# Will this change to a Trainium2 kernel pass its check?

The kernel runs 3 model parts in a row (eva02, sana, gemma270) on the 8 cores of one Trainium2 chip. It is written with Tile and Bass and kept as a source tree under src/, which a build step joins into one file. The check builds it, runs it in the instruction-level simulator with the race detector on, and compares the outputs with a reference. The source before the change passes.

## The change

~~~diff
--- a/src/eva02/attention.py
+++ b/src/eva02/attention.py
@@ -38,23 +38,27 @@
     mx.unit(3, 0, 0)
     warm(7, 3)
     mx.unit(3, 1, 1)
-    warm(7, 4)
+    warm(7, 8)
     mx.read[3] = [pr.read["val", 0]]
     s.pe.wait(*pr.turned[Q, 1])
     mx.prepare(0)
     rows = mx.rows(0, 6)
     mix.open(0, mx.read[0] + mx.read[1])
-    warm(7, 3)
+    warm(7, 2)
     s.pe.wait(*pr.read["val", 1])
     def between(r):
+        if r == 1:
+            warm(4, 4)
         mx.unit(4 + r // 2, r % 2, 3)
     end = mix.chunk(0, 2, rows, between)
     mx.prepare(1)
+    s.pe.wait(*mix.s_read[0][0])
+    warm(0, 6)
     rows = mx.rows(1, 6)
     mix.open(1, [])
-    warm(7, 3)
+    warm(7, 2)
     mix.divide(0, 2, end, on_act=False)
-    end = mix.chunk(1, 3, rows, between=lambda r: warm(7, 2) if r < 2 else None)
+    end = mix.chunk(1, 3, rows, between=lambda r: warm(7, 4) if r == 1 else None)
     for i in range(2):
         s.hold(*mix.s_read[i][0], env.arena.pairs[i])
     mix.divide(1, 3, end, on_act=True)
--- a/src/eva02/mlp_in.py
+++ b/src/eva02/mlp_in.py
@@ -4,6 +4,7 @@
 def open_residual(env, s, t):
     nc, ar, c = env.nc, env.arena, env.consts
     env.rows.wait(s)
+    env.vec_b.transpose(s, c.ident, 0, 6)
     for ch in range(2):
         c5 = slice(ch * 512, ch * 512 + 512)
         env.rows.open(c.ones, ar.bank(ch), "e_b_o", c5)
--- a/src/eva02/own_norm.py
+++ b/src/eva02/own_norm.py
@@ -11,8 +11,8 @@
         nc.scalar.dma_start(out=t["angles"][:, i], in_=g(n)[:, :].rearrange("(t p) c -> p t c", p=128)).then_inc(env.sem("angles"), 16)
     env.stream.pump(s, 1)
     env.vec_a.load(s, nc.sync, True)
+    env.rows.load(nc.sync)
     env.vec_b.load(s, nc.sync, True)
-    env.rows.load(nc.sync)
     ready = c.make(s)
     norm = RowNorm(env, s, "e_a", 1e-6)
     s.dve.wait_dma(env.sem("x_own"), 16)
@@ -38,8 +38,6 @@
         for h in range(2):
             n = s.pool.sig(nc.gpsimd.tensor_copy(ex[:, i, :, h], t["angles"][:, i].unsqueeze(3).to_broadcast([128, 8, 32, 2])))
     spin(nc, s, ar, 6, c.ident, c.half[:].rearrange("p a b -> p (a b)"), 10, [])
-    env.vec_a.transpose(s, c.ident, 0, 7)
-    env.vec_b.transpose(s, c.ident, 0, 7)
     s.pe.wait(s.pool, n)
     for i in range(2):
         for k in range(8):
@@ -47,6 +45,7 @@
         p = s.pe.sig(v)
         s.act.wait(s.pe, p)
         a = s.act.sig(nc.scalar.copy(t["trig"][:, i], ar.bank16(4 + i)))
+    env.vec_a.transpose(s, c.ident, 0, 7)
     nc.scalar.preload_act_table_set("natural_log_exp_and_others")
     spin(nc, s, ar, 6, c.ident, t["expand"][:, 0, 0:512], 30, [])
     s.uses(t["expand"], t["angles"], t["trig"], c.half, ar.pairs[2], ar.pairs[3])
~~~

## Review

The diff moves vec_a.transpose and vec_b.transpose, and moves rows.load ahead of vec_b.load. This look asks where those names, the module own_norm, and the functions open_residual and spin, are defined and used across src/.

~~~text
$ grep -rnE 'vec_a|vec_b|\brows\.(load|wait|open)|open_residual|def spin|def transpose|class (Rows|Vec|Columns)|own_norm' src
src/sana/layer.py:7:    attend.open_residual(env, s, t)
src/sana/layer.py:20:    s.uses(env.consts.half, env.vec_b.cols, env.rows.tile, *env.arena.pairs)
src/sana/layer.py:48:        s.uses(t["h2T_s"], t["h2T_s_par"], env.vec_b.cols)
src/sana/mlp.py:21:    nc, ar, xh, v = env.nc, env.arena, t["xh_s"], env.vec_b
src/sana/mlp.py:30:    nc, ar, v, got, width = env.nc, env.arena, env.vec_b, [], lambda m: 128 if m < 11 else 32
src/sana/mlp.py:57:            env.rows.open(env.consts.ones, ar.bank(banks[n])[:, 0:384], "s_b_mdown", slice(n * 384, n * 384 + 384))
src/sana/enter.py:7:    nc, ar, x, xh, v = env.nc, env.arena, t["y"], t["xh_s"], env.vec_b
src/sana/enter.py:32:            env.rows.open(c.ones, ar.bank(banks[i][n])[:, 0:384], key, slice(n * 384, n * 384 + 384))
src/sana/enter.py:72:    s.uses(*(t[n] for n in ("xh_s", "hT_s", "kk", "vv", "bd", "part_in", "x2")), env.vec_b.cols, env.consts.half, *env.arena.pairs)
src/sana/attend.py:5:    nc, ar, v = env.nc, env.arena, env.vec_b
src/sana/attend.py:27:def open_residual(env, s, t):
src/sana/attend.py:29:    env.rows.wait(s)
src/sana/attend.py:32:        env.rows.open(c.ones, ar.bank(5 + n)[:, 0:384], "s_b_o", cols)
src/common/warm.py:1:def spin(nc, s, arena, bank, lhsT, rhs, n, ready):
src/common/vectors.py:2:class Vectors:
src/common/vectors.py:24:    def transpose(self, s, ident, ready, bank):
src/common/env.py:14:        self.vec_a = Vectors(tc, arena, "vec_a", 1856, [("e_" + n, e(n)) for n in ("g_m", "b_m", "g_hid", "b_hid", "b_q", "b_k", "b_v")]
src/common/env.py:16:        self.vec_b = Vectors(tc, arena, "vec_b", 2624, [("s_" + n, s(n)) for n in ("g_a", "b_a", "g_m", "b_m", "b_q", "b_mup")])
src/gemma270/hand.py:12:    nc, v, c = env.nc, env.vec_a, env.consts
src/gemma270/layer.py:15:        s.uses(*(t[x] for x in names.split()), env.vec_a.cols, env.consts.half, env.consts.small, *pairs)
src/gemma270/layer.py:23:        s.uses(*(t[x] for x in "x2_all sq r_m h_n h2_g ge hid_g part".split()), env.vec_a.cols, env.consts.half, env.consts.small, *pairs[1:3])
src/gemma270/layer.py:27:        s.uses(*(t[x] for x in "parts y_sum sq r_m h_n x2_all out_T out_g".split()), env.vec_a.cols, env.consts.half, env.consts.small, pairs[3])
src/gemma270/mlp.py:5:    nc, v, x = env.nc, env.vec_a, t["x2_all"]
src/gemma270/mlp.py:47:    nc, ar, v, y = env.nc, env.arena, env.vec_a, t["y_sum"]
src/gemma270/project.py:8:    nc, x, v = env.nc, tokens(t), env.vec_a
src/gemma270/leave.py:17:    nc, ar, v = env.nc, env.arena, env.vec_a
src/eva02/layer.py:1:from src.eva02 import attention, gate, hidden, mlp_in, own_norm
src/eva02/layer.py:6:        own_norm.run(env, s, t, g)
src/eva02/layer.py:10:        own_norm.tables(env, s, t)
src/eva02/project.py:23:        self.raw[u] = s.act.sig(nc.scalar.activation(out=out, in_=self.ar.bank(BANK[u]), func=FN.Identity, bias=self.env.vec_a(f"e_b_{'qkv'[i]}"), scale=1.0))
src/eva02/gate.py:13:            env.rows.open(c.ones, ar.bank(banks[i])[:, 0:448], ("e_b_gate", "e_b_up")[i], slice(j * 448, j * 448 + 448))
src/eva02/attention.py:62:    s.uses(*(t[n] for n in names), env.consts.half, env.vec_a.cols)
src/eva02/hidden.py:18:    nc, v, hid, h = env.nc, env.vec_a, t["hid"][:, tile], []
src/eva02/hidden.py:59:    s.uses(t["h2T"], t["hid"], t["hidT"], env.consts.half, env.vec_a.cols, *ar.pairs[2:])
src/eva02/hidden.py:64:        env.rows.open(env.consts.ones, env.arena.bank(2 + ch), "e_b_down", slice(ch * 512, ch * 512 + 512))
src/eva02/own_norm.py:13:    env.vec_a.load(s, nc.sync, True)
src/eva02/own_norm.py:14:    env.vec_b.load(s, nc.sync, True)
src/eva02/own_norm.py:15:    env.rows.load(nc.sync)
src/eva02/own_norm.py:41:    env.vec_a.transpose(s, c.ident, 0, 7)
src/eva02/own_norm.py:42:    env.vec_b.transpose(s, c.ident, 0, 7)
(46 lines in all)
~~~

The grep showed Vectors and its transpose in src/common/vectors.py (lines 2 and 24), vec_b's readers in src/sana, and vec_a read in src/eva02/project.py line 23. This look asks what load and transpose write, wait for and signal, and how the ready and bank arguments are used.

~~~text
$ cat -n src/common/vectors.py | sed -n '1,70p'
1	from src.common.ops import BF16, F32
2	class Vectors:
3	    def __init__(self, tc, arena, name, at, entries):
4	        self.nc, self.arena, self.entries, self.col, n = tc.nc, arena, entries, {}, 0
5	        for key, vec in entries:
6	            self.col[key] = n
7	            n += -(-vec.shape[0] // 128)
8	        self.n = n
9	        self.rows = arena.place(name + "_rows", [128, 128], BF16, "consts", at + 512)
10	        self.cols = arena.place(name + "_cols", [128, 128], F32, "consts", at)
11	        self.landed, self.total = tc.alloc_semaphore(name), 0
12	    def load(self, s, queue, clear):
13	        if clear:
14	            queue.wait_ge(s.dve.sem, s.dve.sig(self.nc.vector.memset(self.rows[:], 0.0)))
15	        s.uses(self.rows)
16	        for key, vec in self.entries:
17	            at, full = self.col[key], vec.shape[0] // 128
18	            if full:
19	                queue.dma_start(out=self.rows[at:at + full, :], in_=vec[0:full * 128].rearrange("(k p) -> k p", p=128)).then_inc(self.landed, 16)
20	                self.total += 16
21	            if vec.shape[0] % 128:
22	                queue.dma_start(out=self.rows[at + full:at + full + 1, 0:vec.shape[0] % 128], in_=vec[full * 128:].unsqueeze(0)).then_inc(self.landed, 16)
23	                self.total += 16
24	    def transpose(self, s, ident, ready, bank):
25	        s.pe.wait_dma(self.landed, self.total)
26	        s.pe.wait(s.dve, max(ready, s.dve.n))
27	        ps = self.arena.bank16(bank)[:, 0:self.n]
28	        n = s.pe.sig(self.nc.tensor.transpose(ps, self.rows[0:self.n, :], ident[0:self.n, 0:self.n]))
29	        s.dve.wait(s.pe, n)
30	        s.uses(self.rows, self.cols)
31	        self.ready = s.dve.sig(self.nc.vector.tensor_copy(self.cols[:, 0:self.n], ps))
32	        return self.ready
33	    def __call__(self, key, k=0):
34	        return self.cols[:, self.col[key] + k:self.col[key] + k + 1]
~~~

The grep showed both transposes at lines 41 and 42 of src/eva02/own_norm.py. This look asks what stands around the moved calls there, which banks the neighbours use and what is waited for before each.

~~~text
$ cat -n src/eva02/own_norm.py | sed -n '1,75p'
1	from src.common.norm import RowNorm
2	from src.common.turn import Turner
3	from src.common.warm import spin
4	def run(env, s, t, g):
5	    nc, c, x, xh = env.nc, env.consts, t["x_own"], t["xh"]
6	    nc.scalar.preload_act_table_set("abs_reciprocal_sqrt_and_small")
7	    nc.sync.dma_start(out=x[:], in_=g("x")[:, :]).then_inc(env.sem("x_own"), 16)
8	    env.vec_n.load(s, nc.scalar, False)
9	    c.load(nc.scalar)
10	    for i, n in enumerate(("cos", "sin")):
11	        nc.scalar.dma_start(out=t["angles"][:, i], in_=g(n)[:, :].rearrange("(t p) c -> p t c", p=128)).then_inc(env.sem("angles"), 16)
12	    env.stream.pump(s, 1)
13	    env.vec_a.load(s, nc.sync, True)
14	    env.vec_b.load(s, nc.sync, True)
15	    env.rows.load(nc.sync)
16	    ready = c.make(s)
17	    norm = RowNorm(env, s, "e_a", 1e-6)
18	    s.dve.wait_dma(env.sem("x_own"), 16)
19	    norm.chunk(x[:, 0:512])
20	    norm.chunk(x[:, 512:1024])
21	    norm.finish()
22	    v = env.vec_n
23	    v.transpose(s, c.ident, ready, 7)
24	    s.act.wait(s.dve, v.ready)
25	    s.dve.wait(s.dve, v.ready)
26	    before = [(s.dve, s.dve.n)]
27	    quarters = [norm.apply(xh[:, i * 256:i * 256 + 256], x[:, i * 256:i * 256 + 256]) for i in range(4)]
28	    tiles = [(xh[:, k * 128:k * 128 + 128], quarters[k // 2], v("e_g_a", k), v("e_b_a", k), (t["hT_a"], t["hT_b"])[k // 4][:, k % 4, :]) for k in range(8)]
29	    got = Turner(nc, s, env.arena, c.ident, tiles, [0, 1, 2, 3], before, lanes=(s.act, s.dve)).all()
30	    for k in (1, 3, 5, 7):
31	        s.hold(*got[k], (t["hT_a"], t["hT_b"])[k // 4])
32	    s.uses(x, xh, t["angles"], env.rows.tile, *(env.arena.pairs[i] for i in (0, 1, 3)))
33	def tables(env, s, t):
34	    nc, ar, c = env.nc, env.arena, env.consts
35	    s.pool.wait_dma(env.sem("angles"), 32)
36	    ex = t["expand"][:].rearrange("p i (t h j two) -> p i t h j two", t=8, h=2, j=32)
37	    for i in range(2):
38	        for h in range(2):
39	            n = s.pool.sig(nc.gpsimd.tensor_copy(ex[:, i, :, h], t["angles"][:, i].unsqueeze(3).to_broadcast([128, 8, 32, 2])))
40	    spin(nc, s, ar, 6, c.ident, c.half[:].rearrange("p a b -> p (a b)"), 10, [])
41	    env.vec_a.transpose(s, c.ident, 0, 7)
42	    env.vec_b.transpose(s, c.ident, 0, 7)
43	    s.pe.wait(s.pool, n)
44	    for i in range(2):
45	        for k in range(8):
46	            v = nc.tensor.transpose(ar.bank16(4 + i)[:, k * 128:k * 128 + 128], t["expand"][:, i, k * 128:k * 128 + 128], c.ident)
47	        p = s.pe.sig(v)
48	        s.act.wait(s.pe, p)
49	        a = s.act.sig(nc.scalar.copy(t["trig"][:, i], ar.bank16(4 + i)))
50	    nc.scalar.preload_act_table_set("natural_log_exp_and_others")
51	    spin(nc, s, ar, 6, c.ident, t["expand"][:, 0, 0:512], 30, [])
52	    s.uses(t["expand"], t["angles"], t["trig"], c.half, ar.pairs[2], ar.pairs[3])
~~~

The diff edits warm-up counts and a wait in src/eva02/attention.py and no printed line shows them in full yet. This look asks which banks warm writes there, and what the waits around the changed lines order.

~~~text
$ cat -n src/eva02/attention.py | sed -n '1,75p'
1	from src.common.warm import spin
2	from src.eva02.mixing import Mixing
3	from src.eva02.project import K, Q, V, Projections
4	from src.eva02.scores import Maxima
5	from src.gemma270 import cache
6	def run(env, s, t):
7	    pr, mx, mix = Projections(env, s, t), Maxima(env, s, t), Mixing(env, s, t)
8	    warm = lambda bank, n: spin(env.nc, s, env.arena, bank, env.consts.ident, t["raw"][:, K, 0:512], n, [])
9	    for u in ((K, 0), (K, 1), (Q, 0)):
10	        pr.matmuls(u, range(4))
11	    pr.finish((K, 0), range(4, 8))
12	    pr.finish((K, 1), range(4, 8))
13	    pr.turn((K, 0))
14	    pr.finish((Q, 0), range(4, 8))
15	    pr.turn((K, 1))
16	    env.stream.pump(s, 14, after=(s.pe, pr.last))
17	    pr.matmuls((V, 0), range(4))
18	    pr.turn((Q, 0))
19	    pr.finish((V, 0), range(4, 8))
20	    pr.matmuls((Q, 1), range(4))
21	    for u in ((K, 0), (K, 1), (Q, 0)):
22	        s.pe.wait(*pr.turned[u])
23	    mx.unit(0, 0, 0, [pr.read[K, 1]])
24	    mx.unit(0, 1, 1, [pr.read[V, 0], pr.read[Q, 0]])
25	    pr.finish((Q, 1), range(4, 8))
26	    mx.unit(1, 0, 0)
27	    pr.matmuls((V, 1), range(4))
28	    pr.turn((Q, 1), on_pool=True)
29	    mx.unit(1, 1, 1)
30	    pr.finish((V, 1), range(4, 8))
31	    env.stream.give(s, pr.load, pr.last)
32	    cache.load_values(env, s, t, s.pe, pr.last)
33	    mx.unit(2, 0, 0)
34	    pr.values(0, 6, pr.free[6])
35	    mx.unit(2, 1, 1)
36	    pr.values(1, 4, [pr.read[V, 1], pr.read[Q, 1]])
37	    s.pe.wait(*pr.free[7][0])
38	    mx.unit(3, 0, 0)
39	    warm(7, 3)
40	    mx.unit(3, 1, 1)
41	    warm(7, 4)
42	    mx.read[3] = [pr.read["val", 0]]
43	    s.pe.wait(*pr.turned[Q, 1])
44	    mx.prepare(0)
45	    rows = mx.rows(0, 6)
46	    mix.open(0, mx.read[0] + mx.read[1])
47	    warm(7, 3)
48	    s.pe.wait(*pr.read["val", 1])
49	    def between(r):
50	        mx.unit(4 + r // 2, r % 2, 3)
51	    end = mix.chunk(0, 2, rows, between)
52	    mx.prepare(1)
53	    rows = mx.rows(1, 6)
54	    mix.open(1, [])
55	    warm(7, 3)
56	    mix.divide(0, 2, end, on_act=False)
57	    end = mix.chunk(1, 3, rows, between=lambda r: warm(7, 2) if r < 2 else None)
58	    for i in range(2):
59	        s.hold(*mix.s_read[i][0], env.arena.pairs[i])
60	    mix.divide(1, 3, end, on_act=True)
61	    names = ("all_a", "all_b", "raw", "trig", "turn_a", "turn_b", "qk", "val", "probs", "m_row", "max_part", "max_neg", "max_t", "recip", "mix")
62	    s.uses(*(t[n] for n in names), env.consts.half, env.vec_a.cols)
~~~

The diff adds vec_b.transpose with bank 6 to open_residual in src/eva02/mlp_in.py. This look asks who else uses bank 6 around that call and which waits stand before it.

~~~text
$ cat -n src/eva02/mlp_in.py | sed -n '1,70p'
1	from src.common.norm import RowNorm
2	from src.common.turn import Turner
3	from src.common.warm import spin
4	def open_residual(env, s, t):
5	    nc, ar, c = env.nc, env.arena, env.consts
6	    env.rows.wait(s)
7	    for ch in range(2):
8	        c5 = slice(ch * 512, ch * 512 + 512)
9	        env.rows.open(c.ones, ar.bank(ch), "e_b_o", c5)
10	        nc.tensor.matmul(ar.bank(ch), c.ident, t["x_own"][:, c5], start=False, stop=False)
11	    spin(nc, s, ar, 2, c.ident, t["x_own"][:, 0:512], 6, [])
12	def out_projection(env, s, t):
13	    nc, ar = env.nc, env.arena
14	    norm = RowNorm(env, s, "e_m", 1e-6)
15	    loads = [env.stream.take(s) for _ in range(3)]
16	    for ch in range(2):
17	        c5 = slice(ch * 512, ch * 512 + 512)
18	        for k in range(8):
19	            v = nc.tensor.matmul(ar.bank(ch), t["own"][:, k, :], loads[k // 3][1][:, k % 3, c5], start=False, stop=k == 7)
20	        p = s.pe.sig(v)
21	        norm.chunk(ar.bank(ch), (s.pe, p))
22	    for n, _ in loads:
23	        env.stream.give(s, n, p)
24	    norm.finish()
25	    spin(nc, s, ar, 2, env.consts.ident, t["own"][:].rearrange("p a b -> p (a b)")[:, 0:512], 6, [])
26	    return norm
27	def second_norm(env, s, t, norm):
28	    nc, ar, xh, v, pair = env.nc, env.arena, t["xh"], env.vec_a, env.arena.pairs[0]
29	    q = [norm.apply(xh[:, i * 256:i * 256 + 256], pair[:, i * 256:i * 256 + 256]) for i in range(4)]
30	    tiles = [(xh[:, k * 128:k * 128 + 128], q[k // 2], v("e_g_m", k), v("e_b_m", k), t["h2T"][:, k, :]) for k in range(8)]
31	    got = Turner(nc, s, ar, env.consts.ident, tiles, [2, 3, 6, 7], lanes=(s.act, s.dve)).all()
32	    for i, x in enumerate(got[1::2]):
33	        s.hold(*x, t["h2T"], ar.pairs[(1, 1, 3, 3)[i]])
34	    s.act.wait(*q[3])
35	    a = s.act.sig(nc.scalar.copy(t["x2"][:], pair[:, :]))
36	    s.hold(s.act, a, pair, t["x2"])
37	    nc.scalar.preload_act_table_set("silu_and_others")
38	def run(env, s, t):
39	    open_residual(env, s, t)
40	    second_norm(env, s, t, out_projection(env, s, t))
41	    s.uses(t["own"], t["x_own"], t["xh"], env.consts.half, env.vec_a.cols, env.rows.tile)
~~~

Those lines showed that transpose in src/common/vectors.py line 26 makes PE wait for every DVE signal so far, so vec_b's old call made PE wait for vec_a's DVE copy. Hazards: ACT reading vec_a.cols at project.py line 23, bank 6 reuse, vec_b_rows overwritten before its later transpose, attention's banks 0, 4 and 7, and queue order. This look asks what guards the ACT read.

~~~text
$ cat -n src/eva02/project.py | sed -n '1,80p'
1	from src.common.ops import ADD, FN, MULT
2	Q, K, V = 0, 1, 2
3	BANK = {(K, 0): 0, (K, 1): 1, (Q, 0): 2, (V, 0): 3, (Q, 1): 4, (V, 1): 5}
4	TURN = {(K, 0): 6, (K, 1): 7, (Q, 0): 6, (Q, 1): 7}
5	class Projections:
6	    def __init__(self, env, s, t):
7	        self.env, self.s, self.t = env, s, t
8	        self.nc, self.ar, self.c = env.nc, env.arena, env.consts
9	        self.raw, self.turned, self.free, self.read = {}, {}, {}, {}
10	        self.load, self.w = env.stream.take(s)
11	    def matmuls(self, u, ks):
12	        i, ch = u
13	        for k in ks:
14	            src = self.t["all_b" if k > 3 else "all_a"]
15	            v = self.nc.tensor.matmul(self.ar.bank(BANK[u]), self.w[:, i, k, :], src[:, ch * 4:ch * 4 + 4, k % 4 * 128:k % 4 * 128 + 128],
16	                                      start=k == 0, stop=k == 7)
17	        return v
18	    def finish(self, u, ks=range(8)):
19	        nc, s, (i, ch) = self.nc, self.s, u
20	        n = s.pe.sig(self.matmuls(u, ks))
21	        s.act.wait(s.pe, n)
22	        out = self.t["raw"][:, i, ch * 512:ch * 512 + 512]
23	        self.raw[u] = s.act.sig(nc.scalar.activation(out=out, in_=self.ar.bank(BANK[u]), func=FN.Identity, bias=self.env.vec_a(f"e_b_{'qkv'[i]}"), scale=1.0))
24	        self.read[u] = (s.act, self.raw[u])
25	        self.last = n
26	    def turn(self, u, on_pool=False):
27	        nc, s, t, (i, ch) = self.nc, self.s, self.t, u
28	        c5 = slice(ch * 512, ch * 512 + 512)
29	        bank, raw, b = self.ar.bank(TURN[u]), t["raw"][:, i, c5], len(self.turned) % 2
30	        s.pe.wait(s.act, self.raw[u])
31	        for w in self.free.get(TURN[u], []):
32	            s.pe.wait(*w)
33	        p = s.pe.sig(nc.tensor.matmul(bank, self.c.rot, raw, start=True, stop=True))
34	        s.pool.wait(s.act, self.raw[u])
35	        for w in self.free.get(("turn", b), []):
36	            s.pool.wait(*w)
37	            s.dve.wait(*w)
38	        a = s.pool.sig(nc.gpsimd.tensor_tensor(out=t["turn_a"][:, b], in0=raw, in1=t["trig"][:, 0, c5], op=MULT))
39	        s.dve.wait(s.pe, p)
40	        m = s.dve.sig(nc.vector.tensor_tensor(out=t["turn_b"][:, b], in0=bank, in1=t["trig"][:, 1, c5], op=MULT))
41	        self.free[TURN[u]] = [(s.dve, m)]
42	        lane, eng = (s.pool, nc.gpsimd) if on_pool else (s.dve, nc.vector)
43	        lane.wait(s.pool, a)
44	        lane.wait(s.dve, m)
45	        self.turned[u] = (lane, lane.sig(eng.tensor_tensor(out=t["qk"][:, i, c5], in0=t["turn_a"][:, b], in1=t["turn_b"][:, b], op=ADD)))
46	        self.free["turn", b] = [self.turned[u]]
47	    def values(self, ch, bank, free):
48	        nc, s, t = self.nc, self.s, self.t
49	        s.pe.wait(s.act, self.raw[V, ch])
50	        for w in free:
51	            s.pe.wait(*w)
52	        for j in range(4):
53	            col = ch * 512 + j * 128
54	            v = nc.tensor.transpose(self.ar.bank16(bank)[:, j * 128:j * 128 + 128], t["raw"][:, V, col:col + 128], self.c.ident)
55	        p = s.pe.sig(v)
56	        s.act.wait(s.pe, p)
57	        out = t["val"][:, ch * 4:ch * 4 + 4].rearrange("p a b -> p (a b)")
58	        self.read["val", ch] = (s.act, s.act.sig(nc.scalar.copy(out, self.ar.bank16(bank)[:, 0:512])))
~~~

The attention lines showed mix.open, mix.chunk and mix.divide around the changed warms, with Mixing imported from src/eva02/mixing.py at line 2. This look asks which banks Mixing writes and reads, what s_read holds when the new wait indexes it, and when between runs.

~~~text
$ cat -n src/eva02/mixing.py | sed -n '1,75p'
1	from src.common.ops import FN, MULT
2	ROWS = [slice(0, 64), slice(64, 128)]
3	PROBS = 6
4	class Mixing:
5	    def __init__(self, env, s, t):
6	        self.s, self.t, self.nc, self.ar, self.c = s, t, env.nc, env.arena, env.consts
7	        self.n, self.s_read, self.p_read, self.rec_read = 0, [[], []], [None] * PROBS, []
8	    def open(self, ch, waits):
9	        for w in waits:
10	            self.s.pe.wait(*w)
11	        self.ahead = [self._dots(ch, r) for r in range(2)]
12	    def chunk(self, ch, out_pair, waits, between=None):
13	        for w in waits:
14	            self.s.pe.wait(*w)
15	        exps = []
16	        for r in range(9):
17	            if r < 8:
18	                exps.append(self._scores(ch, r))
19	                if between:
20	                    between(r)
21	            if r > 0:
22	                self._products(r - 1, out_pair, exps[r - 1])
23	        return self.s.pe.n
24	    def _dots(self, ch, r):
25	        k, c5 = self.n % 2, slice(ch * 512, ch * 512 + 512)
26	        self.n += 1
27	        for w in self.s_read[k]:
28	            self.s.pe.wait(*w)
29	        for h in range(2):
30	            qk = self.t["qk"]
31	            self.nc.tensor.matmul(self.ar.pairs[k][:, h * 512:h * 512 + 512], qk[ROWS[h], 1, r * 128:r * 128 + 128], qk[ROWS[h], 0, c5], start=True, stop=False)
32	        return k, (self.n - 1) % PROBS
33	    def _scores(self, ch, r):
34	        nc, s, t = self.nc, self.s, self.t
35	        k, slot = self.ahead[r] if r < 2 else self._dots(ch, r)
36	        c5 = slice(ch * 512, ch * 512 + 512)
37	        for h in range(2):
38	            one = slice(h * 64, h * 64 + 1)
39	            v = nc.tensor.matmul(self.ar.pairs[k][:, h * 512:h * 512 + 512], self.c.ones[one, :], t["m_row"][one, c5], start=False, stop=True)
40	        p = s.pe.sig(v)
41	        if self.p_read[slot]:
42	            s.act.wait(*self.p_read[slot])
43	        s.act.wait(s.pe, p)
44	        a = s.act.sig(nc.scalar.activation(out=t["probs"][:, slot].rearrange("p h c -> p (h c)"), in_=self.ar.pairs[k][:, :], func=FN.Exp, scale=0.125))
45	        self.s_read[k] = [(s.act, a)]
46	        return slot, a
47	    def _products(self, r, out_pair, exp):
48	        nc, s, t = self.nc, self.s, self.t
49	        slot, a = exp
50	        s.pe.wait(s.act, a)
51	        for b in range(2):
52	            for h in range(2):
53	                lhs = self.c.ones[:, 0:64] if b else t["val"][:, r, h * 64:h * 64 + 64]
54	                v = nc.tensor.matmul(self.ar.pairs[out_pair][ROWS[h], b * 512:b * 512 + 512], lhs, t["probs"][:, slot, h, :], start=r == 0, stop=r == 7)
55	        self.p_read[slot] = (s.pe, s.pe.sig(v))
56	    def divide(self, ch, out_pair, ready, on_act):
57	        nc, s, t, rec = self.nc, self.s, self.t, self.t["recip"]
58	        o = self.ar.pairs[out_pair]
59	        if on_act:
60	            for w in self.rec_read:
61	                s.act.wait(*w)
62	            s.act.wait(s.pe, ready)
63	            a = s.act.sig(nc.scalar.activation(out=rec[:], in_=o[:, 512:1024], func=FN.Ln))
64	            s.act.wait(s.act, a)
65	            a = s.act.sig(nc.scalar.activation(out=rec[:], in_=rec[:], func=FN.Exp, scale=-1.0))
66	            s.dve.wait(s.act, a)
67	        else:
68	            s.dve.wait(s.pe, ready)
69	            a = s.dve.sig(nc.vector.reciprocal(out=rec[:], in_=o[:, 512:1024]))
70	            s.dve.wait(s.dve, a)
71	        n = s.dve.sig(nc.vector.tensor_tensor(out=t["mix"][:, ch * 4:ch * 4 + 4, :].rearrange("p a b -> p (a b)"), in0=o[:, 0:512], in1=rec[:], op=MULT))
72	        self.rec_read = [(s.dve, n)]
73	        s.hold(s.dve, n, o)
~~~

Line 31 of vectors.py sets a ready attribute, lines 24 and 25 of src/eva02/own_norm.py use one, and the tiles sit in an arena region named consts. This look asks where ready is waited for across src/ and which tiles are placed in the same region.

~~~text
$ grep -rnE '\.ready\b|"consts"|\.place\(' src
src/common/rowbias.py:5:        self.tile = arena.place(name, [128, width], BF16, region, at)
src/common/norm.py:3:    p = lambda n, w, o: arena.place(f"{name}_{n}", [128, w], F32, "consts", at + o)
src/common/norm.py:20:        self.ready = s.act.sig(nc.scalar.activation(out=m["rs"][:], in_=m["mv"][:, 1:2], func=FN.Abs_reciprocal_sqrt, bias=self.eps, scale=1.0))
src/common/norm.py:23:        s.dve.wait(s.act, self.ready)
src/common/arena.py:4:SIZES = {"consts": 5696, "rows": 5120, "cache": 34816, "land": 19200, "work": 47552, "ring": SLOTS * SLOT}
src/common/arena.py:22:        return {n: self.place(n, *p) for n, p in plan.items()}
src/common/stream.py:10:        self.slots = [arena.place(f"slot{i}", [128, SLOT // 2], BF16, "ring", i * SLOT) for i in range(SLOTS)]
src/common/consts.py:13:        self.full = arena.place("tables_f", [128, 2, 128], F32, "consts", 0)
src/common/consts.py:14:        self.half = arena.place("tables_b", [128, 3, 128], BF16, "consts", 1024)
src/common/consts.py:15:        self.small = arena.place("small", [128, 8], F32, "consts", 1792)
src/common/vectors.py:9:        self.rows = arena.place(name + "_rows", [128, 128], BF16, "consts", at + 512)
src/common/vectors.py:10:        self.cols = arena.place(name + "_cols", [128, 128], F32, "consts", at)
src/common/vectors.py:31:        self.ready = s.dve.sig(self.nc.vector.tensor_copy(self.cols[:, 0:self.n], ps))
src/common/vectors.py:32:        return self.ready
src/eva02/scores.py:24:        self.ready = s.dve.sig(nc.vector.tensor_scalar(out=t["max_neg"][:, :, i4].rearrange("p h i -> p i h"), in0=t["max_t"][:], scalar1=-1.0, scalar2=None, op0=MULT))
src/eva02/scores.py:29:        s.pe.wait(s.dve, self.ready)
src/eva02/own_norm.py:24:    s.act.wait(s.dve, v.ready)
src/eva02/own_norm.py:25:    s.dve.wait(s.dve, v.ready)
~~~

The first grep showed src/eva02/layer.py calling own_norm.run at line 6 and own_norm.tables at line 10. This look asks which sections separate tables, attention and mlp_in.

~~~text
$ cat -n src/eva02/layer.py | sed -n '1,50p'
1	from src.eva02 import attention, gate, hidden, mlp_in, own_norm
2	from src.gemma270 import cache
3	def run(env, t, ex):
4	    section, g = env.lanes.section, lambda n: env.ins["eva02_" + n]
5	    with section("e_norm") as s:
6	        own_norm.run(env, s, t, g)
7	    for name, out, src in (("h_a", "all_a", "hT_a"), ("h_b", "all_b", "hT_b")):
8	        ex.gather(name, t[out][:], t[src][:].rearrange("p a b -> p (a b)"))
9	    with section("e_tables") as s:
10	        own_norm.tables(env, s, t)
11	    with section("e_attention") as s:
12	        attention.run(env, s, t)
13	    ex.swap("mix", t["own"][:], t["mix"][:])
14	    env.stream.settle()
15	    with section("e_out") as s:
16	        mlp_in.run(env, s, t)
17	    ex.to_partner("h2", t["h2T_par"][:], t["h2T"][:])
18	    env.stream.settle()
19	    with section("e_gate") as s:
20	        gate.run(env, s, t)
21	    ex.to_partner("stats", t["stat_par"][:], t["stat"][:])
22	    env.stream.settle()
23	    with section("e_down") as s:
24	        cache.turn_keys(env, s, t, 0, [2, 3], lanes=(s.act, s.dve))
25	        s.uses(env.arena.pairs[1])
26	        loads = hidden.down_partner(env, s, t)
27	    ex.to_partner("part", t["part_in"][:], t["part_out"][:])
28	    env.stream.settle()
29	    return loads
~~~

project.py lines 18 to 23 show ACT reading vec_a.cols behind a PE wait, with no DVE wait in these lines; layer.py lines 9 to 12 put a section boundary between tables and attention. Within mixing.py, chunk 0 first writes bank 4 at _products of row 0. This look asks where section, hold and uses are defined, and at which offsets RowNorm places beside vec_b.

~~~text
$ grep -rnE 'def (section|hold|uses|sig|wait|wait_dma|__enter__|__exit__|finish|apply)\b|class .*(Lane|Section)|held|\bat\b.*=|RowBias\(|Vectors\(|def statistics|tile_critical|critical' src/common
src/common/rowbias.py:11:            queue.dma_start(out=self.tile[p:p + 1, at:at + n], in_=vec[:].unsqueeze(0)).then_inc(self.landed, 16)
src/common/rowbias.py:12:    def wait(self, s):
src/common/rowbias.py:15:        p, at = self.where[key]
src/common/rowbias.py:16:        return self.nc.tensor.matmul(out, ones[p:p + 1, :], self.tile[p:p + 1, at + cols.start:at + cols.stop], start=True, stop=stop)
src/common/norm.py:15:    def finish(self):
src/common/norm.py:21:    def apply(self, out, src):
src/common/arena.py:19:        assert at % 32 == 0 and at + size <= length, (name, region, at, size, length)
src/common/lanes.py:2:class Lane:
src/common/lanes.py:5:    def sig(self, inst):
src/common/lanes.py:9:    def wait(self, other, n):
src/common/lanes.py:13:    def wait_dma(self, sem, n):
src/common/lanes.py:15:class Section:
src/common/lanes.py:21:    def hold(self, lane, n, *tensors):
src/common/lanes.py:23:    def uses(self, *tensors):
src/common/lanes.py:33:class Lanes:
src/common/lanes.py:39:    def section(self, name):
src/common/lanes.py:43:        with self.tc.tile_critical(name=name, done=done):
src/common/vectors.py:17:            at, full = self.col[key], vec.shape[0] // 128
src/common/vectors.py:19:                queue.dma_start(out=self.rows[at:at + full, :], in_=vec[0:full * 128].rearrange("(k p) -> k p", p=128)).then_inc(self.landed, 16)
src/common/vectors.py:22:                queue.dma_start(out=self.rows[at + full:at + full + 1, 0:vec.shape[0] % 128], in_=vec[full * 128:].unsqueeze(0)).then_inc(self.landed, 16)
src/common/env.py:13:        self.vec_n = Vectors(tc, arena, "vec_n", 3392, [("e_" + n, e(n)) for n in ("g_a", "b_a")])
src/common/env.py:14:        self.vec_a = Vectors(tc, arena, "vec_a", 1856, [("e_" + n, e(n)) for n in ("g_m", "b_m", "g_hid", "b_hid", "b_q", "b_k", "b_v")]
src/common/env.py:16:        self.vec_b = Vectors(tc, arena, "vec_b", 2624, [("s_" + n, s(n)) for n in ("g_a", "b_a", "g_m", "b_m", "b_q", "b_mup")])
src/common/env.py:17:        self.rows = RowBias(tc, arena, "rows", "rows", 0, 2496, [
~~~

The grep placed Lane, Section, hold, uses and section in src/common/lanes.py at lines 2 to 43, and vec_n at offset 3392 beside vec_b at 2624; RowNorm's own offset was not shown. This look asks what a section's end waits for when a signal was neither held nor waited on by another engine, as vec_a's DVE copy now is.

~~~text
$ cat -n src/common/lanes.py | sed -n '1,60p'
1	from contextlib import contextmanager
2	class Lane:
3	    def __init__(self, eng, sem):
4	        self.eng, self.sem, self.n, self.seen = eng, sem, 0, {}
5	    def sig(self, inst):
6	        inst.then_inc(self.sem, 1)
7	        self.n += 1
8	        return self.n
9	    def wait(self, other, n):
10	        if n > self.seen.get(id(other), 0):
11	            self.seen[id(other)] = n
12	            self.eng.wait_ge(other.sem, n)
13	    def wait_dma(self, sem, n):
14	        self.eng.wait_ge(sem, n)
15	class Section:
16	    def __init__(self, nc, sems):
17	        self.pe, self.act, self.dve, self.pool = (
18	            Lane(e, s) for e, s in zip((nc.tensor, nc.scalar, nc.vector, nc.gpsimd), sems)
19	        )
20	        self.done, self.all, self.late = {}, [], []
21	    def hold(self, lane, n, *tensors):
22	        self.done.setdefault((lane.sem, n), []).extend(t[:] for t in tensors)
23	    def uses(self, *tensors):
24	        self.all.extend(tensors)
25	    def close(self):
26	        for tensor, given in self.late:
27	            if not given():
28	                self.all.append(tensor)
29	        lanes = [x for x in (self.pe, self.act, self.dve, self.pool) if x.n]
30	        for x in lanes:
31	            self.hold(x, x.n, *self.all)
32	        return self.done
33	class Lanes:
34	    def __init__(self, tc):
35	        self.tc = tc
36	        self.sets = [[tc.alloc_semaphore(f"{e}{i}") for e in ("pe", "act", "dve", "pool")] for i in range(2)]
37	        self.turn = 0
38	    @contextmanager
39	    def section(self, name):
40	        s = Section(self.tc.nc, self.sets[self.turn])
41	        self.turn ^= 1
42	        done = {}
43	        with self.tc.tile_critical(name=name, done=done):
44	            yield s
45	            done.update(s.close())
~~~

lanes.py lines 25 to 32 answered it: close holds each tensor in uses against the last count of each lane that signalled, so vec_a's DVE copy is covered at e_tables' end. Open are the banks in attention. The ready grep pointed to src/eva02/scores.py; this look asks which banks unit, prepare and rows write and read, against the new warms on banks 4 and 0 and those on 7.

~~~text
$ cat -n src/eva02/scores.py | sed -n '1,60p'
1	from src.common.ops import MAX, MULT, X
2	ROWS = [slice(0, 64), slice(64, 128)]
3	class Maxima:
4	    def __init__(self, env, s, t):
5	        self.s, self.t, self.nc, self.ar, self.c = s, t, env.nc, env.arena, env.consts
6	        self.read = {}
7	    def unit(self, i, half, pair, free=()):
8	        nc, s, qk, banks = self.nc, self.s, self.t["qk"], self.ar.pairs[pair]
9	        for w in list(free) + self.read.get(pair, []):
10	            s.pe.wait(*w)
11	        for h in range(2):
12	            r = ROWS[h]
13	            v = nc.tensor.matmul(banks[:, h * 512:h * 512 + 512], qk[r, 0, i * 128:i * 128 + 128], qk[r, 1, half * 512:half * 512 + 512], start=True, stop=True)
14	        p = s.pe.sig(v)
15	        s.dve.wait(s.pe, p)
16	        n = s.dve.sig(nc.vector.tensor_reduce(out=self.t["max_part"][:, i, half], in_=banks[:].rearrange("p (h c) -> p h c", h=2), axis=X, op=MAX))
17	        self.read[pair] = [(s.dve, n)]
18	    def prepare(self, ch):
19	        nc, s, t = self.nc, self.s, self.t
20	        i4 = slice(ch * 4, ch * 4 + 4)
21	        s.dve.wait(s.dve, s.dve.n)
22	        n = s.dve.sig(nc.vector.tensor_tensor(out=t["max_t"][:], in0=t["max_part"][:, i4, 0], in1=t["max_part"][:, i4, 1], op=MAX))
23	        s.dve.wait(s.dve, n)
24	        self.ready = s.dve.sig(nc.vector.tensor_scalar(out=t["max_neg"][:, :, i4].rearrange("p h i -> p i h"), in0=t["max_t"][:], scalar1=-1.0, scalar2=None, op0=MULT))
25	    def rows(self, ch, bank):
26	        nc, s, t = self.nc, self.s, self.t
27	        for w in self.read[bank // 2]:
28	            s.pe.wait(*w)
29	        s.pe.wait(s.dve, self.ready)
30	        ps = self.ar.bank(bank)
31	        for h in range(2):
32	            for j in range(4):
33	                v = nc.tensor.matmul(ps[h * 64:h * 64 + 1, j * 128:j * 128 + 128], t["max_neg"][:, h, ch * 4 + j:ch * 4 + j + 1], self.c.ident, start=True, stop=True)
34	        p = s.pe.sig(v)
35	        c5 = slice(ch * 512, ch * 512 + 512)
36	        s.dve.wait(s.pe, p)
37	        s.act.wait(s.pe, p)
38	        n = s.dve.sig(nc.vector.tensor_copy(t["m_row"][0:1, c5], ps[0:1, :]))
39	        a = s.act.sig(nc.scalar.copy(t["m_row"][64:65, c5], ps[64:65, :]))
40	        self.read[bank // 2] = [(s.dve, n), (s.act, a)]
41	        return self.read[bank // 2]
~~~

scores.py answered it: unit writes and DVE reads the pair passed, rows writes the bank passed, and rows line 27 makes PE wait for that pair's readers. The printed attention calls pass pairs 0, 1, 3 and bank 6, so no Maxima reader was found on bank 4. Open is whether the check agrees with the trace on banks, vector tiles and section ordering.

## Verdict

1. vec_a.transpose moves behind the trig copies of e_tables, vec_b.transpose to e_out; rows.load precedes vec_b.load; warms change.
2. Weightiest: ACT reads vec_a.cols at project.py 23. Formerly vec_b.transpose made PE wait for vec_a's DVE copy (vectors.py 26), ahead of ACT's wait on PE. Now close (lanes.py 29-31) holds vec_a.cols to DVE's last count; attention.py 62 declares it. Tile likely waits at entry.
3. vec_b on bank 6: Lane counts restart per section, so line 26 does not cover attention's readers. divide holds pair 3 to the DVE product, behind ACT's Ln (mixing.py 63-73); mlp_in.py 33 declares pair 3. Later Turner's PE needs xh from norm.apply, likely DVE work after the copy.
4. vec_b.load lies in run's first section, and run contains no sana section, so sana's readers follow e_out.
5. warm(4,4) precedes _products(0), Mixing's first write of pair 2 (mixing.py 16-22); val 1's ACT read is waited for at attention.py 48.
6. warm(0,6) follows row 6's ACT read, and PE had waited for row 7's. Bank 7 warms follow PE's wait on pr.free[7][0] (attention.py 37), the later ones also rows' wait (scores.py 27), and precede _products(0) on pair 3.
7. Queue order: vec_b waits for its own DVE memset; transpose waits for the full DMA total. RowNorm's offset and Tile's entry waits stay unread, weighed as small.

Forecast: passes.

## The check

~~~text
tile_stack_eva02_sana_gemma270.py: 42 modules, 1648 lines
Relative error of output 0 in the simulator: 4.787e-03
Relative error of output 1 in the simulator: 4.311e-03
Relative error of output 2 in the simulator: 5.671e-03
1 passed
~~~

## What the pass rests on

The check answered that the changed kernel passes. The trace left open how Tile turns the done dictionary of lanes.py lines 42 to 45 into waits. This look asks where tile_critical and its done argument are documented or implemented in the library.

~~~text
$ grep -rnE 'tile_critical|done\b.*(dict|=|sem)' lib/concourse
(library or docs, not printed)
~~~

The trace also left the body of spin unread; the first grep put it at line 1 of src/common/warm.py. This look asks whether spin starts an accumulation, which matters for a warm on bank 4, and whether it signals any lane.

~~~text
$ cat -n src/common/warm.py | sed -n '1,20p'
1	def spin(nc, s, arena, bank, lhsT, rhs, n, ready):
2	    for w in ready:
3	        s.pe.wait(*w)
4	    width = rhs.shape[-1]
5	    for _ in range(n):
6	        v = nc.tensor.matmul(arena.bank(bank)[:, 0:width], lhsT, rhs, start=True, stop=True)
7	    return s.pe.sig(v)
~~~

The grep pointed to lib/concourse/tile_rust.pyi lines 849 to 854 for tile_critical and its done argument; warm.py line 6 showed each spin matmul starting and stopping its own accumulation, with one PE signal at line 7. This look asks what done adds to a section's exit and what the next section's entry waits for.

~~~text
$ cat -n lib/concourse/tile_rust.pyi | sed -n '849,925p'
(library or docs, not printed)
~~~

Those stub lines gave the signature alone and did not show what done adds at entry or exit. The open point is still whether a count left out of done leaves the reader unordered. This look asks what the documentation pages say of done and of tile_critical.

~~~text
$ grep -rnE 'done=|`done`|tile_critical' docs
(library or docs, not printed)
~~~

The grep answered with docs/trainium-docs/programming-models/02-tile.md, lines 118 to 160, which describe critical sections: several keys of one tile must all be reached, and values count from entry. This look asks in those lines what becomes of an access or a semaphore increment that done does not cover.

~~~text
$ cat -n docs/trainium-docs/programming-models/02-tile.md | sed -n '135,170p'
(library or docs, not printed)
~~~

The section edges likely guard the moved vectors. Inside the attention body the new warm on bank 4 rests on its row and on PE's wait at attention.py 48 for val 1's ACT read. This run asks what follows when that warm comes after products of chunk 0 have started in the same bank.

The choice of row 1 puts warm(4, 4) ahead of _products(0), whose start=True matmul opens chunk 0's accumulation in pair 2 (mixing.py lines 16 to 22 and 54). Each spin matmul also has start=True (warm.py line 6). At row 7 the warm follows _products(5), so it should overwrite the sums of rows 0 to 5 in bank 4 with raw keys, while bank 5 keeps the full denominators. PE's own order should then give wrong values for chunk 0 without a race.

~~~diff
--- a/src/eva02/attention.py
+++ b/src/eva02/attention.py
@@ -47,7 +47,7 @@
     warm(7, 2)
     s.pe.wait(*pr.read["val", 1])
     def between(r):
-        if r == 1:
+        if r == 7:
             warm(4, 4)
         mx.unit(4 + r // 2, r % 2, 3)
     end = mix.chunk(0, 2, rows, between)
~~~

Wrong values are likely: the run should end without a race or deadlock, and the comparison with the reference should fail, most likely on output 0, because chunk 0's attention numerators lose rows 0 to 5 and gain raw keys.

~~~text
tile_stack_eva02_sana_gemma270.py: 42 modules, 1648 lines
E   concourse.bass_interp.WorkerFailure: Worker process crashed during simulation: 1 (exit code 1), 2 (exit code 1), 3 (exit code 1), 4 (exit code 1), 5 (exit code 1), 6 (exit code 1), 7 (exit code 1), 8 (exit code 1)
E   Worker 1 raised RuntimeError: I-767: start=True matmul into pair2 clears the has_written bits of its PSUM bank on partitions 0-127 while an accumulation group is still open there (no stop=True yet): that group's next start=False matmul would overwrite its partial sums instead of accumulating
E   caused by RuntimeError: in instruction I-767: OpDebugInfo(OpDebugInfoData { op_name: None, tensorizer_id: None, filename: Some("tile_stack_eva02_sana_gemma270.py"), lineno: Some(343), bass_funcname: Some("common_warm__spin"), kernel_name: Some("test_tile_stack_eva02_sana_gemma270:timed_kernel"), 
E   (The other workers' errors are in this exception's `raised`, and on stderr.)
1 failed
~~~

## Why

In src/eva02/attention.py, warm(4, 4) runs at row 1 of chunk 0. By mixing.py lines 16 to 22 that precedes _products(0), which opens the chunk's accumulation in pair 2; this version passed. With the warm at row 7, after _products(5), the run stopped at I-767: a start=True matmul from spin met a group still open in pair2. This bears out the row choice. No run isolates the moved vec_a and vec_b transposes, the rows.load order, the added s_read wait or the other warms.

The try's forecast slipped in expecting the run to end and fail the comparison with the reference; the simulator raised a RuntimeError at the warm itself.

In the source before and the version that passed, warms that between issued on a chunk's output pair preceded that chunk's _products(0); the one moved to row 7 of chunk 0 failed.

Read before the verdict: src/common/vectors.py:1-70, src/eva02/own_norm.py:1-75, src/eva02/attention.py:1-75, src/eva02/mlp_in.py:1-70, src/eva02/project.py:1-80, src/eva02/mixing.py:1-75, src/eva02/layer.py:1-50, src/common/lanes.py:1-60, src/eva02/scores.py:1-60.
